# Will this change to a Trainium2 kernel pass its check?

The kernel runs 3 model parts in a row (gptneo, yuan, nllbd) on the 8 cores of one Trainium2 chip. It is written with Tile and Bass and kept as a source tree under src/, which a build step joins into one file. The check builds it, runs it in the instruction-level simulator with the race detector on, and compares the outputs with a reference. The source before the change passes.

## The change

~~~diff
--- a/src/common/exchange.py
+++ b/src/common/exchange.py
@@ -3,8 +3,10 @@
 LANDING = ["g_got", "y0", "y_mix", "y1", "n_got", "n_mixes", "n_parts", "y2"]
 def opened(core, slots):
     return core.tc.collective(replica_groups=[list(range(8))], sems=len(slots), shared_outs=[core.mem[n] for n in LANDING])
-def gather(core, out, own, arrived, sent, pattern):
-    core.cc.remote_dma_broadcast_einops(out, own, remote_sem=core.slot[arrived], local_sem=core.slot[sent], repeat=pattern)
-def scatter(core, out, parts, arrived, sent, pattern, sizes):
-    core.cc.remote_dma_broadcast_einops(out, parts, remote_sem=core.slot[arrived], local_sem=core.slot[sent], rearrange=pattern, sizes=sizes)
+def gather(core, out, own, arrived, sent):
+    slot = core.slot
+    core.cc.remote_dma_broadcast_einops(out, own, remote_sem=slot[arrived], local_sem=slot[sent], repeat="R p f -> S p R f")
+def scatter(core, out, parts, arrived, sent):
+    slot = core.slot
+    core.cc.remote_dma_broadcast_einops(out, parts, remote_sem=slot[arrived], local_sem=slot[sent], rearrange="R p S f -> S p R f")
 
--- /dev/null
+++ b/src/common/products.py
@@ -0,0 +1,10 @@
+def chain(core, acc, pairs, start=True, stop=True):
+    n = len(pairs)
+    for i, (a, b) in enumerate(pairs):
+        x = core.nc.tensor.matmul(acc, a, b, start=start and i == 0, stop=stop and i == n - 1)
+    return x
+def row(core, acc, bias, stop=False):
+    return core.nc.tensor.matmul(acc, core.mem["ones"][0:1, :], bias, start=True, stop=stop)
+def add(core, acc, terms, start=False, stop=False):
+    return chain(core, acc, [(core.mem["ident"], t) for t in terms], start, stop)
+
--- /dev/null
+++ b/src/common/softmax.py
@@ -0,0 +1,10 @@
+from src.common.types import ACT, ALU
+def exponentials(core, out, scores, shift, scale, total):
+    return core.nc.scalar.activation(out, scores, ACT.Exp, bias=shift, scale=scale, accum_out=total)
+def shares(core, parts, total, inverse, sem, at):
+    dve, s = core.nc.vector, core.sem[sem]
+    dve.reciprocal(inverse, total).then_inc(s, 1)
+    dve.wait_ge(s, at + 1)
+    for out, values in parts:
+        dve.tensor_scalar(out, values, inverse, None, ALU.mult).then_inc(s, 1)
+
--- /dev/null
+++ b/src/gptneo/config.py
@@ -0,0 +1,6 @@
+WIDTH = 2048
+HIDDEN = 8192 // 8
+EPS = 1e-5
+BLOCKS = WIDTH // 128
+UNITS = HIDDEN // 128
+
--- a/src/gptneo/norm.py
+++ b/src/gptneo/norm.py
@@ -2,12 +2,13 @@
 from src.common.norm import row_stats
 from src.common.types import ALU
 from src.common.vectors import ROWS, first
+from src.gptneo.config import EPS, WIDTH
 def run(core):
     nc, mem, sem = core.nc, core.mem, core.sem
     pe, act, dve = nc.tensor, nc.scalar, nc.vector
     small, xn = mem["small"], mem["g_xn"]
     dve.wait_ge(sem["g_in"], 16)
-    row_stats(core, mem["g_x"], 2048, 1e-5, small[:, 0:24], small[:, 24:26], small[:, 26:28], "g_norm", 0)
+    row_stats(core, mem["g_x"], WIDTH, EPS, small[:, 0:24], small[:, 24:26], small[:, 26:28], "g_norm", 0)
     dve.wait_ge(sem["g_norm"], 4)
     dve.tensor_scalar(xn, mem["g_x"], small[:, 24:25], small[:, 27:28], ALU.subtract, ALU.mult).then_inc(sem["g_xn"], 1)
     vectors.turn(core)
--- a/src/gptneo/reduce.py
+++ b/src/gptneo/reduce.py
@@ -1,24 +1,22 @@
+from src.common import products
+from src.common.exchange import ARRIVED, gather, scatter
 from src.common.vectors import WIDTHS, first
-from src.common.exchange import ARRIVED, gather, scatter
 def send_parts(core):
     sem, pool = core.sem, core.nc.gpsimd
     pool.wait_ge(sem["g_pa"], 2)
     pool.wait_ge(sem["g_pv"], 2)
-    scatter(core, core.mem["g_got"], core.mem["g_part"], "g_parts", "sent", "R p S f -> S p R f", None)
+    scatter(core, core.mem["g_got"], core.mem["g_part"], "g_parts", "sent")
 def run(core):
     nc, mem, sem = core.nc, core.mem, core.sem
     pe, dve, pool = nc.tensor, nc.vector, nc.gpsimd
-    acc, y0_own, y0 = mem["g_y0"], mem["y0_own"], mem["y0"]
+    acc, at = mem["g_y0"], first(WIDTHS, "gptneo_b_down")
     pe.wait_ge(sem["g_own"], 1)
-    at = first(WIDTHS, "gptneo_b_down")
-    pe.matmul(acc, mem["ident"], mem["x_own"], start=True, stop=False)
-    pe.matmul(acc, mem["ones"][0:1, :], mem["brow"][0:1, at : at + 256], start=False, stop=False)
+    products.row(core, acc, mem["brow"][0:1, at : at + 256])
+    products.add(core, acc, [mem["x_own"]])
     pe.wait_ge(sem["g_parts"], ARRIVED)
-    for r in range(8):
-        i = pe.matmul(acc, mem["ident"], mem["g_got"][:, r], start=False, stop=r == 7)
-    i.then_inc(sem["g_y0p"], 1)
+    products.add(core, acc, [mem["g_got"][:, r] for r in range(8)], stop=True).then_inc(sem["g_y0p"], 1)
     dve.wait_ge(sem["g_y0p"], 1)
-    dve.tensor_copy(y0_own, acc).then_inc(sem["g_y0"], 1)
+    dve.tensor_copy(mem["y0_own"], acc).then_inc(sem["g_y0"], 1)
     pool.wait_ge(sem["g_y0"], 1)
-    gather(core, y0, y0_own, "g_y0_all", "sent", "R p f -> S p R f")
+    gather(core, mem["y0"], mem["y0_own"], "g_y0_all", "sent")
 
--- a/src/nllbd/attend.py
+++ b/src/nllbd/attend.py
@@ -1,22 +1,7 @@
-from src.common.types import ACT, ALU, FREE
 from src.common.exchange import gather
-BLOCKS = (1, 3)
-FLIPPED = (2, 1)
-def queries(core, i):
-    nc, mem, sem = core.nc, core.mem, core.sem
-    pe, act, dve = nc.tensor, nc.scalar, nc.vector
-    if i == 0:
-        pe.wait_ge(sem["mask"], 2)
-        for h in range(2):
-            pe.matmul(mem[f"n_sc{h}"][:, :128], mem["ident"], mem["mask"], start=True, stop=False)
-    pe.wait_ge(sem["n_post"], (2, 6)[i])
-    for b, bank in ((0, "n_qp"), (1, "n_kp"))[: FLIPPED[i]]:
-        pe.transpose(mem[bank], mem["n_out"][:, 128 * b : 128 * b + 128], mem["ident"]).then_inc(sem["n_flip"], 1)
-    act.wait_ge(sem["n_flip"], 2 * i + 1)
-    act.activation(mem["n_qT"], mem["n_qp"], ACT.Copy, scale=0.125).then_inc(sem["n_flipe"], 1)
-    if i == 0:
-        dve.wait_ge(sem["n_flip"], 2)
-        dve.tensor_copy(mem["n_kT"], mem["n_kp"]).then_inc(sem["n_flipe"], 1)
+from src.common.softmax import exponentials, shares
+from src.common.types import FREE
+from src.nllbd.config import BLOCKS
 def run(core, i):
     nc, mem, sem = core.nc, core.mem, core.sem
     pe, act, dve, pool = nc.tensor, nc.scalar, nc.vector, nc.gpsimd
@@ -33,12 +18,11 @@
         dve.reduce_max(small[:, 32 + h : 33 + h], mem[f"n_sc{h}"][:, :n], FREE, negate=True).then_inc(sem["n_max"], 1)
     for h in range(2):
         act.wait_ge(sem["n_max"], 2 * i + h + 1)
-        act.activation(mem["n_p"][:, h, :n], mem[f"n_sc{h}"][:, :n], ACT.Exp, bias=small[:, 32 + h : 33 + h], accum_out=small[:, 34 + h : 35 + h]).then_inc(sem["n_exp"], 1)
+        exponentials(core, mem["n_p"][:, h, :n], mem[f"n_sc{h}"][:, :n], small[:, 32 + h : 33 + h], 1.0, small[:, 34 + h : 35 + h]).then_inc(sem["n_exp"], 1)
     for h in range(2):
         dve.wait_ge(sem["n_exp"], 2 * i + h + 1)
-        dve.reciprocal(small[:, 36 + h : 37 + h], small[:, 34 + h : 35 + h]).then_inc(sem["n_prob"], 1)
-        dve.wait_ge(sem["n_prob"], 4 * i + 2 * h + 1)
-        dve.tensor_scalar(mem["n_pb"][:, h, :n], mem["n_p"][:, h, :n], small[:, 36 + h : 37 + h], None, ALU.mult).then_inc(sem["n_prob"], 1)
+        part = (mem["n_pb"][:, h, :n], mem["n_p"][:, h, :n])
+        shares(core, [part], small[:, 34 + h : 35 + h], small[:, 36 + h : 37 + h], "n_prob", 4 * i + 2 * h)
         pe.wait_ge(sem["n_prob"], 4 * i + 2 * h + 2)
         for c in range(BLOCKS[i]):
             x = pe.transpose(mem[f"n_pt{h}"][:, c, :], mem["n_pb"][:, h, 128 * c : 128 * c + 128], mem["ident"])
@@ -59,5 +43,5 @@
         act.wait_ge(sem["sent"], 96)
     act.copy(mem["n_mix_own"], mem["n_mx"]).then_inc(sem["n_mixe"], 1)
     pool.wait_ge(sem["n_mixe"], i + 1)
-    gather(core, mem["n_mixes"], mem["n_mix_own"], ("n_mix_a", "n_mix_c")[i], "sent", "R p f -> S p R f")
+    gather(core, mem["n_mixes"], mem["n_mix_own"], ("n_mix_a", "n_mix_c")[i], "sent")
 
--- /dev/null
+++ b/src/nllbd/config.py
@@ -0,0 +1,12 @@
+EPS = 1e-5
+SCALE = 0.125
+SITES = ("a", "c", "m")
+WIDTH = {"a": 384, "c": 128, "m": 512}
+COL = {"a": 0, "c": 384, "m": 512}
+BIAS = {"a": "nllbd_b_q", "c": "nllbd_b_cq", "m": "nllbd_b_up"}
+PIECES = (((0, 256), (256, 384)), ((0, 128),), ((0, 256), (256, 512)))
+POSTS = (0, 4, 6, 10)
+US = (0, 2, 3)
+BLOCKS = (1, 3)
+BEFORE = (3, 5, 7)
+
--- a/src/nllbd/ffn.py
+++ b/src/nllbd/ffn.py
@@ -1,7 +1,6 @@
-from src.common.exchange import ARRIVED, gather, scatter
+from src.common.exchange import scatter
 from src.common.stream import RING, RING_NAMES
 from src.common.types import ACT, ALU
-from src.common.vectors import WIDTHS, first
 from src.nllbd.plan import W_DOWN
 def run(core):
     nc, mem, sem = core.nc, core.mem, core.sem
@@ -30,24 +29,5 @@
     dve.tensor_copy(part[:, 512:1024], mem["n_dn1"]).then_inc(sem["n_dnv"], 1)
     pool.wait_ge(sem["n_dna"], 1)
     pool.wait_ge(sem["n_dnv"], 1)
-    scatter(core, mem["n_parts"], mem["n_part"], "n_parts", "sent", "R p S f -> S p R f", None)
-def reduce(core):
-    nc, mem, sem = core.nc, core.mem, core.sem
-    pe, dve, pool = nc.tensor, nc.vector, nc.gpsimd
-    acc, at = mem["n_y"], first(WIDTHS, "nllbd_b_down")
-    pe.wait_ge(sem["n_xc"], 4)
-    pe.matmul(acc, mem["ones"][0:1, :], mem["brow"][0:1, at : at + 128], start=True, stop=False)
-    pe.matmul(acc, mem["ident"], mem["n_x_bf"], start=False, stop=False)
-    pe.wait_ge(sem["n_x"], 2)
-    pe.matmul(acc, mem["ident"], mem["n_x_lo"], start=False, stop=False)
-    pe.wait_ge(sem["n_parts"], ARRIVED)
-    for r in range(8):
-        x = pe.matmul(acc, mem["ident"], mem["n_parts"][:, r, :], start=False, stop=r == 7)
-    x.then_inc(sem["n_y2"], 1)
-    dve.wait_ge(sem["n_y2"], 1)
-    dve.tensor_copy(mem["n_y2_own"], acc).then_inc(sem["n_y2e"], 1)
-    pool.wait_ge(sem["n_y2e"], 1)
-    gather(core, mem["y2"], mem["n_y2_own"], "n_y2_all", "sent", "R p f -> S p R f")
-    dve.wait_ge(sem["n_y2_all"], ARRIVED)
-    pool.wait_ge(sem["sent"], 176)
+    scatter(core, mem["n_parts"], mem["n_part"], "n_parts", "sent")
 
--- a/src/nllbd/norm.py
+++ b/src/nllbd/norm.py
@@ -1,7 +1,7 @@
+from src.common import products
 from src.common.exchange import ARRIVED, gather
 from src.common.types import ACT, ALU, F32
-from src.nllbd.plan import COL, SITES, WIDTH
-BEFORE = (3, 5, 7)
+from src.nllbd.config import BEFORE, COL, EPS, PIECES, POSTS, SITES, US, WIDTH
 def send(core, i, x, x_bf):
     nc, mem, sem = core.nc, core.mem, core.sem
     pe, act, dve, pool = nc.tensor, nc.scalar, nc.vector, nc.gpsimd
@@ -17,10 +17,7 @@
     dve.bn_stats(pay.bitcast(F32)[:, 64:70], x).then_inc(sem["n_pay"], 1)
     pool.wait_ge(sem["n_paye"], i + 1)
     pool.wait_ge(sem["n_pay"], i + 1)
-    gather(core, mem["n_got"].bitcast(F32), pay.bitcast(F32), f"n_pay_{SITES[i]}", "sent", "R p f -> S p R f")
-PIECES = (((0, 256), (256, 384)), ((0, 128),), ((0, 256), (256, 512)))
-POSTS = (0, 4, 6, 10)
-US = (0, 2, 3)
+    gather(core, mem["n_got"].bitcast(F32), pay.bitcast(F32), f"n_pay_{SITES[i]}", "sent")
 def project(core, i):
     nc, mem, sem = core.nc, core.mem, core.sem
     pe, dve, pool = nc.tensor, nc.vector, nc.gpsimd
@@ -30,16 +27,14 @@
     dve.wait_ge(sem[f"n_pay_{site}"], ARRIVED)
     dve.bn_aggr(small[:, 16:18], got.bitcast(F32)[:, :, 64:70]).then_inc(sem["n_stat"], 1)
     dve.wait_ge(sem["n_stat"], 3 * i + 1)
-    dve.tensor_scalar(small[:, 18:19], small[:, 17:18], 1e-5, None, ALU.add).then_inc(sem["n_stat"], 1)
+    dve.tensor_scalar(small[:, 18:19], small[:, 17:18], EPS, None, ALU.add).then_inc(sem["n_stat"], 1)
     pool.wait_ge(sem["n_stat"], 3 * i + 2)
     pool.tensor_tensor(small[:, 19:20], small[:, 18:19], mem["half"], ALU.pow).then_inc(sem["n_stat"], 1)
     pe.wait_ge(sem[f"n_pay_{site}"], ARRIVED)
     dve.wait_ge(sem["n_rowe"], 2 * i + 2)
     for j, (a, b) in enumerate(PIECES[i]):
         at = POSTS[i] + 2 * j
-        for r in range(8):
-            x = pe.matmul(u[j][:, : b - a], got[:, r, 0:128], w[:, r, a:b], start=r == 0, stop=r == 7)
-        x.then_inc(sem["n_u"], 1)
+        products.chain(core, u[j][:, : b - a], [(got[:, r, 0:128], w[:, r, a:b]) for r in range(8)]).then_inc(sem["n_u"], 1)
         dve.wait_ge(sem["n_u"], US[i] + j + 1)
         dve.scalar_tensor_tensor(z[:, a:b], rows[:, 0, a:b], small[:, 16:17], u[j][:, : b - a], ALU.mult, ALU.subtract, reverse1=True).then_inc(sem["n_post"], 1)
         dve.wait_ge(sem["n_post"], at + 1)
--- a/src/nllbd/plan.py
+++ b/src/nllbd/plan.py
@@ -1,16 +1,13 @@
 from src.common.exchange import ARRIVED
+from src.nllbd.config import SITES
 from src.yuan.plan import NEXT, SOURCES
 SEMS = ["n_rows", "n_rowe", "n_mem", "n_meme", "n_pay", "n_payt", "n_paye", "n_payc", "n_stat", "n_u", "n_post"]
 SEMS += ["n_flip", "n_flipe", "n_sc", "n_max", "n_exp", "n_prob", "n_pt", "n_pte", "n_ptv", "n_mix", "n_mixe", "n_x", "n_xc", "n_xs"]
 SEMS += ["n_ht", "n_hida", "n_hidv", "n_dn", "n_dna", "n_dnv", "n_y2", "n_y2e"]
-SITES = ("a", "c", "m")
 SLOTS = [f"n_pay_{s}" for s in SITES] + ["n_mix_a", "n_mix_c", "n_parts", "n_y2_all"]
 MEM, W_CK, W_CV = (SOURCES + i for i in range(3))
 W_QKV, W_CQ = NEXT, NEXT + 4
 W_O, W_UP, W_CO, W_DOWN = (NEXT + i for i in (5, 6, 7, 8))
-WIDTH = {"a": 384, "c": 128, "m": 512}
-COL = {"a": 0, "c": 384, "m": 512}
-BIAS = {"a": "nllbd_b_q", "c": "nllbd_b_cq", "m": "nllbd_b_up"}
 def rows(core, n):
     return core.ins["nllbd_w_" + n][:, :].rearrange("(r p) n -> p r n", p=128)
 def sources(core):
--- a/src/nllbd/prepare.py
+++ b/src/nllbd/prepare.py
@@ -1,6 +1,7 @@
 from src.common.stream import RING, RING_NAMES
 from src.common.vectors import ROWS, WIDTHS, first
-from src.nllbd.plan import BIAS, COL, SITES, W_CQ, W_QKV, W_UP, WIDTH
+from src.nllbd.config import BIAS, COL, SITES, WIDTH
+from src.nllbd.plan import W_CQ, W_QKV, W_UP
 VECTORS = [(f"nllbd_g_{s}", f"nllbd_b_{s}") for s in SITES]
 def row(core, i, j):
     pe, act, mem, sem = core.nc.tensor, core.nc.scalar, core.mem, core.sem
--- /dev/null
+++ b/src/nllbd/queries.py
@@ -0,0 +1,19 @@
+from src.common.types import ACT
+from src.nllbd.config import SCALE
+FLIPPED = (2, 1)
+def run(core, i):
+    nc, mem, sem = core.nc, core.mem, core.sem
+    pe, act, dve = nc.tensor, nc.scalar, nc.vector
+    if i == 0:
+        pe.wait_ge(sem["mask"], 2)
+        for h in range(2):
+            pe.matmul(mem[f"n_sc{h}"][:, :128], mem["ident"], mem["mask"], start=True, stop=False)
+    pe.wait_ge(sem["n_post"], (2, 6)[i])
+    for b, bank in ((0, "n_qp"), (1, "n_kp"))[: FLIPPED[i]]:
+        pe.transpose(mem[bank], mem["n_out"][:, 128 * b : 128 * b + 128], mem["ident"]).then_inc(sem["n_flip"], 1)
+    act.wait_ge(sem["n_flip"], 2 * i + 1)
+    act.activation(mem["n_qT"], mem["n_qp"], ACT.Copy, scale=SCALE).then_inc(sem["n_flipe"], 1)
+    if i == 0:
+        dve.wait_ge(sem["n_flip"], 2)
+        dve.tensor_copy(mem["n_kT"], mem["n_kp"]).then_inc(sem["n_flipe"], 1)
+
--- /dev/null
+++ b/src/nllbd/reduce.py
@@ -0,0 +1,21 @@
+from src.common import products
+from src.common.exchange import ARRIVED, gather
+from src.common.vectors import WIDTHS, first
+def run(core):
+    nc, mem, sem = core.nc, core.mem, core.sem
+    pe, dve, pool = nc.tensor, nc.vector, nc.gpsimd
+    acc, at = mem["n_y"], first(WIDTHS, "nllbd_b_down")
+    pe.wait_ge(sem["n_xc"], 4)
+    products.row(core, acc, mem["brow"][0:1, at : at + 128])
+    products.add(core, acc, [mem["n_x_bf"]])
+    pe.wait_ge(sem["n_x"], 2)
+    products.add(core, acc, [mem["n_x_lo"]])
+    pe.wait_ge(sem["n_parts"], ARRIVED)
+    products.add(core, acc, [mem["n_parts"][:, r, :] for r in range(8)], stop=True).then_inc(sem["n_y2"], 1)
+    dve.wait_ge(sem["n_y2"], 1)
+    dve.tensor_copy(mem["n_y2_own"], acc).then_inc(sem["n_y2e"], 1)
+    pool.wait_ge(sem["n_y2e"], 1)
+    gather(core, mem["y2"], mem["n_y2_own"], "n_y2_all", "sent")
+    dve.wait_ge(sem["n_y2_all"], ARRIVED)
+    pool.wait_ge(sem["sent"], 176)
+
--- a/src/nllbd/residual.py
+++ b/src/nllbd/residual.py
@@ -1,3 +1,4 @@
+from src.common import products
 from src.common.exchange import ARRIVED
 from src.common.stream import RING, RING_NAMES
 from src.common.types import ALU
@@ -6,21 +7,15 @@
 def add(core, i):
     nc, mem, sem = core.nc, core.mem, core.sem
     pe, act, dve = nc.tensor, nc.scalar, nc.vector
-    acc, at = mem["n_y"], first(WIDTHS, ("nllbd_b_o", "nllbd_b_co")[i])
+    acc, load, at = mem["n_y"], (W_O, W_CO)[i], first(WIDTHS, ("nllbd_b_o", "nllbd_b_co")[i])
     pe.wait_ge(sem["n_xc"], 2 * i)
-    pe.matmul(acc, mem["ones"][0:1, :], mem["brow"][0:1, at : at + 128], start=True, stop=False)
-    if i == 0:
-        pe.matmul(acc, mem["ident"], mem["y1_own"][:, 0:128], start=False, stop=False)
-    else:
-        pe.wait_ge(sem["n_x"], 1)
-        pe.matmul(acc, mem["ident"], mem["n_x_bf"], start=False, stop=False)
-        pe.matmul(acc, mem["ident"], mem["n_x_lo"], start=False, stop=False)
-    load = (W_O, W_CO)[i]
+    products.row(core, acc, mem["brow"][0:1, at : at + 128])
+    pe.wait_ge(sem["n_x"], i)
+    products.add(core, acc, [mem["y1_own"][:, 0:128]] if i == 0 else [mem["n_x_bf"], mem["n_x_lo"]])
     pe.wait_ge(sem[RING_NAMES[load % RING]], 16 * (load // RING + 1))
     pe.wait_ge(sem[("n_mix_a", "n_mix_c")[i]], ARRIVED)
-    for r in range(8):
-        x = pe.matmul(acc, mem["n_mixes"][:, r, :], mem[("n_w_o", "n_w_co")[i]][:, r, :], start=False, stop=r == 7)
-    x.then_inc(sem["n_xs"], 1)
+    w = mem[("n_w_o", "n_w_co")[i]]
+    products.chain(core, acc, [(mem["n_mixes"][:, r, :], w[:, r, :]) for r in range(8)], start=False).then_inc(sem["n_xs"], 1)
     act.wait_ge(sem["n_xs"], i + 1)
     act.copy(mem["n_x_bf"], acc).then_inc(sem["n_xc"], 1)
     dve.wait_ge(sem["n_xc"], 2 * i + 1)
--- a/src/schedule.py
+++ b/src/schedule.py
@@ -1,9 +1,10 @@
 from src.common import consts, exchange, stream, vectors, warm
 from src.gptneo import down, norm, reduce, up
 from src.gptneo import plan as gptneo
-from src.nllbd import attend, ffn, prepare, residual, sources
+from src.nllbd import attend, ffn, prepare, queries, residual, sources
 from src.nllbd import norm as norms
 from src.nllbd import plan as nllbd
+from src.nllbd import reduce as total
 from src.yuan import keys, output, project, rotary, scores, softmax, values
 from src.yuan import plan as yuan
 SEMS = consts.NAMES + stream.RING_NAMES + vectors.NAMES + gptneo.SEMS + yuan.SEMS + nllbd.SEMS
@@ -60,7 +61,7 @@
     stream.issue(core, core.nc.scalar, nllbd.late(core, "a"), nllbd.W_O)
     prepare.row(core, 0, 1)
     norms.project(core, 0)
-    attend.queries(core, 0)
+    queries.run(core, 0)
     attend.run(core, 0)
     prepare.row(core, 1, 0)
     prepare.row(core, 1, 1)
@@ -71,7 +72,7 @@
     stream.issue(core, core.nc.scalar, nllbd.late(core, "c"), nllbd.W_CO)
     sources.values(core)
     norms.project(core, 1)
-    attend.queries(core, 1)
+    queries.run(core, 1)
     attend.run(core, 1)
     prepare.row(core, 2, 0)
     warm.run(core, 1, "warm", w)
@@ -84,5 +85,5 @@
     norms.project(core, 2)
     ffn.run(core)
     warm.run(core, 9, "n_rowp", w)
-    ffn.reduce(core)
+    total.run(core)
 
--- /dev/null
+++ b/src/yuan/config.py
@@ -0,0 +1,6 @@
+WIDTH = 2048
+BLOCKS = WIDTH // 128
+EPS = 1e-6
+SCALE = 0.088388348
+SETS, GROUPS, PAIRS = 2, 32, 4
+
--- a/src/yuan/output.py
+++ b/src/yuan/output.py
@@ -1,4 +1,5 @@
 import concourse.bass as bass
+from src.common import products
 from src.common.exchange import ARRIVED, gather
 from src.common.stream import RING, RING_NAMES
 from src.yuan.plan import W_O
@@ -17,14 +18,12 @@
     pe.wait_ge(sem["y_soft"], 16)
     pe.wait_ge(sem["n_ptv"], c)
     pe.wait_ge(sem["y_res"], 1)
-    pe.matmul(acc, mem["ident"], mem["y0_res"][:, c, :], start=True, stop=False)
+    products.add(core, acc, [mem["y0_res"][:, c, :]], start=True)
     pe.wait_ge(sem["y_mixes"], ARRIVED)
-    for k in range(16):
-        i = pe.matmul(acc, mix[:, k // 2, k % 2, :], w[:, k, :], start=False, stop=k == 15)
-    i.then_inc(sem["y_out"], 1)
+    products.chain(core, acc, [(mix[:, k // 2, k % 2, :], w[:, k, :]) for k in range(16)], start=False).then_inc(sem["y_out"], 1)
     dve.wait_ge(sem["y_out"], c + 1)
     dve.tensor_copy(mem["y1_own"][:, 128 * c : 128 * c + 128], acc).then_inc(sem["y_y1"], 1)
 def spread(core):
     core.nc.gpsimd.wait_ge(core.sem["y_y1"], 2)
-    gather(core, core.mem["y1"], core.mem["y1_own"], "y_y1_all", "sent", "R p f -> S p R f")
+    gather(core, core.mem["y1"], core.mem["y1_own"], "y_y1_all", "sent")
 
--- a/src/yuan/project.py
+++ b/src/yuan/project.py
@@ -1,8 +1,9 @@
-from src.common import flip
+from src.common import flip, products
 from src.common.exchange import ARRIVED
 from src.common.stream import RING, RING_NAMES
 from src.common.types import ACT, ALU
 from src.common.vectors import ROWS, first
+from src.yuan.config import BLOCKS, EPS, WIDTH
 from src.yuan.plan import W_QKV
 def run(core):
     nc, mem, sem = core.nc, core.mem, core.sem
@@ -13,7 +14,7 @@
     act.wait_ge(sem["g_y0_all"], ARRIVED)
     act.activation(mem["y_sq"], y0, ACT.Square, accum_out=small[:, 0:1]).then_inc(sem["y_norm"], 1)
     dve.wait_ge(sem["y_norm"], 1)
-    dve.tensor_scalar(small[:, 1:2], small[:, 0:1], 1.0 / 2048, 1e-6, ALU.mult, ALU.add).then_inc(sem["y_norm"], 1)
+    dve.tensor_scalar(small[:, 1:2], small[:, 0:1], 1.0 / WIDTH, EPS, ALU.mult, ALU.add).then_inc(sem["y_norm"], 1)
     pool.wait_ge(sem["y_norm"], 2)
     pool.tensor_tensor(small[:, 2:3], small[:, 1:2], mem["half"], ALU.pow).then_inc(sem["y_norm"], 1)
     for i in (W_QKV, W_QKV + 1):
@@ -22,12 +23,8 @@
     pe.wait_ge(sem["y_hTa"], 2)
     pe.wait_ge(sem["y_hTv"], 2)
     qk, v = mem["y_qk"].rearrange("p a b c -> p (a b c)"), mem["y_v"]
-    for k in range(16):
-        i = pe.matmul(qk, y0T[:, k, :], w[:, k, 0:2, :].rearrange("p a n -> p (a n)"), start=k == 0, stop=k == 15)
-    i.then_inc(sem["y_proj"], 1)
+    products.chain(core, qk, [(y0T[:, k, :], w[:, k, 0:2, :].rearrange("p a n -> p (a n)")) for k in range(BLOCKS)]).then_inc(sem["y_proj"], 1)
     i = W_QKV + 2
     pe.wait_ge(sem[RING_NAMES[i % RING]], 16 * (i // RING + 1))
-    for k in range(16):
-        i = pe.matmul(v, y0T[:, k, :], w[:, k, 2, :], start=k == 0, stop=k == 15)
-    i.then_inc(sem["y_proj"], 1)
+    products.chain(core, v, [(y0T[:, k, :], w[:, k, 2, :]) for k in range(BLOCKS)]).then_inc(sem["y_proj"], 1)
 
--- a/src/yuan/softmax.py
+++ b/src/yuan/softmax.py
@@ -1,5 +1,6 @@
-from src.common.types import ACT, ALU, FREE
-SCALE = 0.088388348
+from src.common.softmax import exponentials, shares
+from src.common.types import ALU, FREE
+from src.yuan.config import SCALE
 def run(core, s):
     nc, mem, sem = core.nc, core.mem, core.sem
     act, dve = nc.scalar, nc.vector
@@ -17,12 +18,9 @@
     dve.wait_ge(soft, at + 2)
     dve.tensor_scalar(small[:, 5:6], small[:, 4:5], -SCALE, None, ALU.mult).then_inc(soft, 1)
     act.wait_ge(soft, at + 3)
-    act.activation(p[:, 0:129], row[:, 0:129], ACT.Exp, bias=small[:, 5:6], scale=SCALE, accum_out=small[:, 6:7]).then_inc(sem["y_exp"], 1)
+    exponentials(core, p[:, 0:129], row[:, 0:129], small[:, 5:6], SCALE, small[:, 6:7]).then_inc(sem["y_exp"], 1)
     dve.wait_ge(sem["y_exp"], s + 1)
-    dve.reciprocal(small[:, 7:8], small[:, 6:7]).then_inc(soft, 1)
-    dve.wait_ge(soft, at + 4)
-    dve.tensor_scalar(pb, p[:, 0:128], small[:, 7:8], None, ALU.mult).then_inc(soft, 1)
-    dve.tensor_scalar(small[:, 8:9], p[:, 128:129], small[:, 7:8], None, ALU.mult).then_inc(soft, 1)
+    shares(core, [(pb, p[:, 0:128]), (small[:, 8:9], p[:, 128:129])], small[:, 6:7], small[:, 7:8], "y_soft", at + 3)
     dve.wait_ge(soft, at + 5)
     dve.transpose(pt.rearrange("p j g -> p (j g)"), pb).then_inc(soft, 1)
     dve.wait_ge(soft, at + 7)
--- a/src/yuan/values.py
+++ b/src/yuan/values.py
@@ -26,5 +26,5 @@
 def send(core):
     core.nc.gpsimd.wait_ge(core.sem["y_mix"], 2)
     own = core.mem["y_mix_own"].rearrange("p h b -> p (h b)")
-    gather(core, core.mem["y_mix"].rearrange("p r h b -> p r (h b)"), own, "y_mixes", "sent", "R p f -> S p R f")
+    gather(core, core.mem["y_mix"].rearrange("p r h b -> p r (h b)"), own, "y_mixes", "sent")
 
~~~

## Review

The diff drops the pattern and sizes arguments of gather and scatter, moves constants out of nllbd/plan.py, nllbd/norm.py, nllbd/attend.py and yuan/softmax.py into config files, and moves functions. Which files in src/nllbd call these helpers or import the moved names?

~~~text
$ grep -rnE 'gather\(|scatter\(|^from|^import|queries|ffn\.|BEFORE' src/nllbd
src/nllbd/norm.py:1:from src.common.exchange import ARRIVED, gather
src/nllbd/norm.py:2:from src.common.types import ACT, ALU, F32
src/nllbd/norm.py:3:from src.nllbd.plan import COL, SITES, WIDTH
src/nllbd/norm.py:4:BEFORE = (3, 5, 7)
src/nllbd/norm.py:12:        eng.wait_ge(sem["sent"], 16 * BEFORE[i])
src/nllbd/norm.py:20:    gather(core, mem["n_got"].bitcast(F32), pay.bitcast(F32), f"n_pay_{SITES[i]}", "sent", "R p f -> S p R f")
src/nllbd/sources.py:1:from src.common.stream import RING, RING_NAMES
src/nllbd/sources.py:2:from src.common.vectors import WIDTHS, first
src/nllbd/sources.py:3:from src.nllbd.plan import MEM, W_CK, W_CV
src/nllbd/plan.py:1:from src.common.exchange import ARRIVED
src/nllbd/plan.py:2:from src.yuan.plan import NEXT, SOURCES
src/nllbd/ffn.py:1:from src.common.exchange import ARRIVED, gather, scatter
src/nllbd/ffn.py:2:from src.common.stream import RING, RING_NAMES
src/nllbd/ffn.py:3:from src.common.types import ACT, ALU
src/nllbd/ffn.py:4:from src.common.vectors import WIDTHS, first
src/nllbd/ffn.py:5:from src.nllbd.plan import W_DOWN
src/nllbd/ffn.py:33:    scatter(core, mem["n_parts"], mem["n_part"], "n_parts", "sent", "R p S f -> S p R f", None)
src/nllbd/ffn.py:50:    gather(core, mem["y2"], mem["n_y2_own"], "n_y2_all", "sent", "R p f -> S p R f")
src/nllbd/prepare.py:1:from src.common.stream import RING, RING_NAMES
src/nllbd/prepare.py:2:from src.common.vectors import ROWS, WIDTHS, first
src/nllbd/prepare.py:3:from src.nllbd.plan import BIAS, COL, SITES, W_CQ, W_QKV, W_UP, WIDTH
src/nllbd/attend.py:1:from src.common.types import ACT, ALU, FREE
src/nllbd/attend.py:2:from src.common.exchange import gather
src/nllbd/attend.py:5:def queries(core, i):
src/nllbd/attend.py:62:    gather(core, mem["n_mixes"], mem["n_mix_own"], ("n_mix_a", "n_mix_c")[i], "sent", "R p f -> S p R f")
src/nllbd/residual.py:1:from src.common.exchange import ARRIVED
src/nllbd/residual.py:2:from src.common.stream import RING, RING_NAMES
src/nllbd/residual.py:3:from src.common.types import ALU
src/nllbd/residual.py:4:from src.common.vectors import WIDTHS, first
src/nllbd/residual.py:5:from src.nllbd.plan import W_CO, W_O
~~~

In src/nllbd the importers of names moved out of plan.py are norm.py and prepare.py, both edited by the diff; sources.py imports MEM, W_CK and W_CV, which stay. The diff leaves attend.py with FREE, BLOCKS, gather, exponentials and shares. Does the body of attend.py use ACT or ALU outside the replaced lines, and do its n_prob counts hold with shares at 4 * i + 2 * h?

~~~text
$ cat -n src/nllbd/attend.py | sed -n '5,63p'
5	def queries(core, i):
6	    nc, mem, sem = core.nc, core.mem, core.sem
7	    pe, act, dve = nc.tensor, nc.scalar, nc.vector
8	    if i == 0:
9	        pe.wait_ge(sem["mask"], 2)
10	        for h in range(2):
11	            pe.matmul(mem[f"n_sc{h}"][:, :128], mem["ident"], mem["mask"], start=True, stop=False)
12	    pe.wait_ge(sem["n_post"], (2, 6)[i])
13	    for b, bank in ((0, "n_qp"), (1, "n_kp"))[: FLIPPED[i]]:
14	        pe.transpose(mem[bank], mem["n_out"][:, 128 * b : 128 * b + 128], mem["ident"]).then_inc(sem["n_flip"], 1)
15	    act.wait_ge(sem["n_flip"], 2 * i + 1)
16	    act.activation(mem["n_qT"], mem["n_qp"], ACT.Copy, scale=0.125).then_inc(sem["n_flipe"], 1)
17	    if i == 0:
18	        dve.wait_ge(sem["n_flip"], 2)
19	        dve.tensor_copy(mem["n_kT"], mem["n_kp"]).then_inc(sem["n_flipe"], 1)
20	def run(core, i):
21	    nc, mem, sem = core.nc, core.mem, core.sem
22	    pe, act, dve, pool = nc.tensor, nc.scalar, nc.vector, nc.gpsimd
23	    n, kT, small = 128 * BLOCKS[i], mem[("n_kT", "n_ckT")[i]], mem["small"]
24	    value = (lambda c: mem["n_out"][:, 256:384]) if i == 0 else (lambda c: mem["n_cv"][:, c, :])
25	    pe.wait_ge(sem["n_flipe"], (2, 3)[i])
26	    if i == 1:
27	        pe.wait_ge(sem["n_meme"], 5)
28	    for h in range(2):
29	        hs = slice(64 * h, 64 * h + 64)
30	        pe.matmul(mem[f"n_sc{h}"][:, :n], mem["n_qT"][hs, :], kT[hs, :], start=i == 1, stop=True).then_inc(sem["n_sc"], 1)
31	    for h in range(2):
32	        dve.wait_ge(sem["n_sc"], 2 * i + h + 1)
33	        dve.reduce_max(small[:, 32 + h : 33 + h], mem[f"n_sc{h}"][:, :n], FREE, negate=True).then_inc(sem["n_max"], 1)
34	    for h in range(2):
35	        act.wait_ge(sem["n_max"], 2 * i + h + 1)
36	        act.activation(mem["n_p"][:, h, :n], mem[f"n_sc{h}"][:, :n], ACT.Exp, bias=small[:, 32 + h : 33 + h], accum_out=small[:, 34 + h : 35 + h]).then_inc(sem["n_exp"], 1)
37	    for h in range(2):
38	        dve.wait_ge(sem["n_exp"], 2 * i + h + 1)
39	        dve.reciprocal(small[:, 36 + h : 37 + h], small[:, 34 + h : 35 + h]).then_inc(sem["n_prob"], 1)
40	        dve.wait_ge(sem["n_prob"], 4 * i + 2 * h + 1)
41	        dve.tensor_scalar(mem["n_pb"][:, h, :n], mem["n_p"][:, h, :n], small[:, 36 + h : 37 + h], None, ALU.mult).then_inc(sem["n_prob"], 1)
42	        pe.wait_ge(sem["n_prob"], 4 * i + 2 * h + 2)
43	        for c in range(BLOCKS[i]):
44	            x = pe.transpose(mem[f"n_pt{h}"][:, c, :], mem["n_pb"][:, h, 128 * c : 128 * c + 128], mem["ident"])
45	        x.then_inc(sem["n_pt"], 1)
46	    act.wait_ge(sem["n_pt"], 2 * i + 1)
47	    act.copy(mem["n_pT"][:, 0, : BLOCKS[i], :], mem["n_pt0"][:, : BLOCKS[i], :]).then_inc(sem["n_pte"], 1)
48	    dve.wait_ge(sem["n_pt"], 2 * i + 2)
49	    dve.tensor_copy(mem["n_pT"][:, 1, : BLOCKS[i], :], mem["n_pt1"][:, : BLOCKS[i], :]).then_inc(sem["n_ptv"], 1)
50	    pe.wait_ge(sem["n_post"], (4, 6)[i])
51	    for h in range(2):
52	        hs = slice(64 * h, 64 * h + 64)
53	        pe.wait_ge(sem[("n_pte", "n_ptv")[h]], i + 1)
54	        for c in range(BLOCKS[i]):
55	            x = pe.matmul(mem["n_mx"][hs, :], value(c)[:, hs], mem["n_pT"][:, h, c, :], start=c == 0, stop=c == BLOCKS[i] - 1)
56	    x.then_inc(sem["n_mix"], 1)
57	    act.wait_ge(sem["n_mix"], i + 1)
58	    if i == 1:
59	        act.wait_ge(sem["sent"], 96)
60	    act.copy(mem["n_mix_own"], mem["n_mx"]).then_inc(sem["n_mixe"], 1)
61	    pool.wait_ge(sem["n_mixe"], i + 1)
62	    gather(core, mem["n_mixes"], mem["n_mix_own"], ("n_mix_a", "n_mix_c")[i], "sent", "R p f -> S p R f")
~~~

attend.run uses ACT and ALU in lines 36 and 41 alone of its printed body, both replaced, shares keeps the n_prob wait for 4 * i + 2 * h + 1, and the wait for + 2 stays in attend.py. Over the whole of src, which calls of gather and scatter remain, and does anything import a removed name?

~~~text
$ grep -rnE '[^_]gather\(|scatter\(|import .*(SCALE|BIAS|COL|WIDTH|SITES|BEFORE|PIECES|gather)|common import|(nllbd|yuan|gptneo) import|n_x"\]|SETS|GROUPS' src
src/main.py:3:from src.common import exchange
src/gptneo/norm.py:1:from src.common import flip, vectors
src/gptneo/reduce.py:1:from src.common.vectors import WIDTHS, first
src/gptneo/reduce.py:2:from src.common.exchange import ARRIVED, gather, scatter
src/gptneo/reduce.py:7:    scatter(core, core.mem["g_got"], core.mem["g_part"], "g_parts", "sent", "R p S f -> S p R f", None)
src/gptneo/reduce.py:23:    gather(core, y0, y0_own, "g_y0_all", "sent", "R p f -> S p R f")
src/gptneo/up.py:3:from src.common.vectors import WIDTHS, first
src/nllbd/norm.py:1:from src.common.exchange import ARRIVED, gather
src/nllbd/norm.py:3:from src.nllbd.plan import COL, SITES, WIDTH
src/nllbd/norm.py:20:    gather(core, mem["n_got"].bitcast(F32), pay.bitcast(F32), f"n_pay_{SITES[i]}", "sent", "R p f -> S p R f")
src/nllbd/sources.py:2:from src.common.vectors import WIDTHS, first
src/nllbd/ffn.py:1:from src.common.exchange import ARRIVED, gather, scatter
src/nllbd/ffn.py:4:from src.common.vectors import WIDTHS, first
src/nllbd/ffn.py:33:    scatter(core, mem["n_parts"], mem["n_part"], "n_parts", "sent", "R p S f -> S p R f", None)
src/nllbd/ffn.py:41:    pe.wait_ge(sem["n_x"], 2)
src/nllbd/ffn.py:50:    gather(core, mem["y2"], mem["n_y2_own"], "n_y2_all", "sent", "R p f -> S p R f")
src/nllbd/prepare.py:2:from src.common.vectors import ROWS, WIDTHS, first
src/nllbd/prepare.py:3:from src.nllbd.plan import BIAS, COL, SITES, W_CQ, W_QKV, W_UP, WIDTH
src/nllbd/attend.py:2:from src.common.exchange import gather
src/nllbd/attend.py:62:    gather(core, mem["n_mixes"], mem["n_mix_own"], ("n_mix_a", "n_mix_c")[i], "sent", "R p f -> S p R f")
src/nllbd/residual.py:4:from src.common.vectors import WIDTHS, first
src/nllbd/residual.py:15:        pe.wait_ge(sem["n_x"], 1)
src/nllbd/residual.py:27:    dve.tensor_copy(mem["n_x"], acc).then_inc(sem["n_xc"], 1)
src/nllbd/residual.py:31:    dve.tensor_tensor(mem["n_x_lo"], mem["n_x"], mem["n_x_bf"], ALU.subtract).then_inc(sem["n_x"], 1)
src/schedule.py:1:from src.common import consts, exchange, stream, vectors, warm
src/schedule.py:2:from src.gptneo import down, norm, reduce, up
src/schedule.py:3:from src.gptneo import plan as gptneo
src/schedule.py:4:from src.nllbd import attend, ffn, prepare, residual, sources
src/schedule.py:5:from src.nllbd import norm as norms
src/schedule.py:6:from src.nllbd import plan as nllbd
src/schedule.py:7:from src.yuan import keys, output, project, rotary, scores, softmax, values
src/schedule.py:8:from src.yuan import plan as yuan
src/schedule.py:69:    norms.send(core, 1, mem["n_x"], mem["n_x_bf"])
src/schedule.py:79:    norms.send(core, 2, mem["n_x"], mem["n_x_bf"])
src/common/exchange.py:6:def gather(core, out, own, arrived, sent, pattern):
src/common/exchange.py:8:def scatter(core, out, parts, arrived, sent, pattern, sizes):
src/build.py:3:The modules import each other as usual, by full path: "from src.common.arena import place", "from src.common import arena".
src/yuan/output.py:2:from src.common.exchange import ARRIVED, gather
src/yuan/output.py:29:    gather(core, core.mem["y1"], core.mem["y1_own"], "y_y1_all", "sent", "R p f -> S p R f")
src/yuan/values.py:1:from src.common.exchange import gather
(42 lines in all)
~~~

The diff adds three files named config.py, a reduce.py in nllbd beside that of gptneo and a common softmax.py beside yuan/softmax.py, which all enter one joined file. How does src/build.py join the modules, and does it keep equal names such as WIDTH, EPS, run and add apart per module?

~~~text
$ cat -n src/build.py | sed -n '1,80p'
1	"""Joins the modules under src/ into the graded kernel file: python src/build.py [output file].
2	
3	The modules import each other as usual, by full path: "from src.common.arena import place", "from src.common import arena".
4	The walk starts at src/main.py. In the joined file each module's top-level names get the module's path as a prefix, so two
5	modules may use the same name. Not supported: "import *", imports of src modules inside a function, look-ups of a
6	module's names by string (globals(), getattr on a module), assignments to another module's names.
7	"""
8	import ast
9	import json
10	import sys
11	from pathlib import Path
12	
13	SRC = Path(__file__).resolve().parent
14	NAME = (SRC / "NAME").read_text().strip()
15	FUNCS = (ast.FunctionDef, ast.AsyncFunctionDef, ast.Lambda)
16	COMPS = (ast.ListComp, ast.SetComp, ast.DictComp, ast.GeneratorExp)
17	
18	
19	def path_of(module):
20	    return SRC.parent / (module.replace(".", "/") + ".py")
21	
22	
23	def bound(nodes):
24	    """Names that these statements bind in their own scope."""
25	    out, todo = set(), list(nodes)
26	    while todo:
27	        n = todo.pop()
28	        if isinstance(n, (ast.FunctionDef, ast.AsyncFunctionDef, ast.ClassDef)):
29	            out.add(n.name)
30	        elif isinstance(n, (ast.Import, ast.ImportFrom)):
31	            out |= {(a.asname or a.name).split(".")[0] for a in n.names}
32	        elif isinstance(n, COMPS):
33	            todo += [x for x in ast.walk(n) if isinstance(x, ast.NamedExpr)]
34	        elif not isinstance(n, ast.Lambda):
35	            if isinstance(n, ast.Name) and not isinstance(n.ctx, ast.Load):
36	                out.add(n.id)
37	            if isinstance(n, (ast.ExceptHandler, ast.MatchAs, ast.MatchStar)) and n.name:
38	                out.add(n.name)
39	            todo += ast.iter_child_nodes(n)
40	    return out
41	
42	
43	class Module:
44	    def __init__(self, name):
45	        self.name, self.text = name, path_of(name).read_text()
46	        self.tree = ast.parse(self.text, str(path_of(name)))
47	        self.prefix = "" if name == "src.main" else name.removeprefix("src.").replace(".", "_") + "__"
48	        self.names, self.modules, self.drop, self.edits, self.strong, self.futures = {}, {}, [], [], set(), []
49	        for n in ast.walk(self.tree):
50	            ours = isinstance(n, ast.ImportFrom) and (n.level or (n.module or "").split(".")[0] == "src")
51	            ours = ours or isinstance(n, ast.Import) and any(a.name.split(".")[0] == "src" for a in n.names)
52	            if ours and (n not in self.tree.body or getattr(n, "level", 0)):
53	                sys.exit(f"{path_of(name)}:{n.lineno}: import src modules at the top of the file, by full path")
54	            if ours:
55	                self.drop.append(n)
56	                for a in n.names:
57	                    if isinstance(n, ast.Import):
58	                        if not a.asname:
59	                            sys.exit(f"{path_of(name)}:{n.lineno}: write 'import {a.name} as x'")
60	                        self.modules[a.asname] = a.name
61	                    elif path_of(f"{n.module}.{a.name}").exists():
62	                        self.modules[a.asname or a.name] = f"{n.module}.{a.name}"
63	                    else:
64	                        self.names[a.asname or a.name] = (n.module, a.name, n.lineno)
65	            elif isinstance(n, ast.ImportFrom) and n.module == "__future__":
66	                self.drop.append(n)
67	        self.own = bound(n for n in self.tree.body if n not in self.drop)
68	        self.imports = list(dict.fromkeys([m for m, _, _ in self.names.values()] + list(self.modules.values())))
69	
70	    def resolve(self, name, at):
71	        if name in self.own:
72	            return self.name, self.prefix + name
73	        if name not in self.names:
74	            sys.exit(f"{at}: {self.name} has no name {name}")
75	        module, there, line = self.names[name]
76	        return load(module).resolve(there, f"{path_of(self.name)}:{line}")
77	
78	    def edit(self, line, col, old, new):
79	        if new != old:
80	            self.edits.append((line, col, old, new))
~~~

build.py lines 44 to 76 resolve each name through its own module, and line 47 gives each module except src.main a path prefix, so equal names in the config files stay apart. In yuan/softmax.py the diff makes shares take the fixed name "y_soft" and the count at + 3. Which semaphore is soft in yuan/softmax.py, what is at for each s, and do the counts of later waits still hold?

~~~text
$ cat -n src/yuan/softmax.py | sed -n '1,40p'
1	from src.common.types import ACT, ALU, FREE
2	SCALE = 0.088388348
3	def run(core, s):
4	    nc, mem, sem = core.nc, core.mem, core.sem
5	    act, dve = nc.scalar, nc.vector
6	    sc, row, p, pb, pt, small = (mem[n] for n in (f"y_sc{s}", "y_s", "y_p", "y_pb", "y_pt", "small"))
7	    at, soft = 8 * s, sem["y_soft"]
8	    dve.wait_ge(sem["y_sn"], 1)
9	    dve.scalar_tensor_tensor(p[:, 0:128], mem["y_sn"][:, s, :], 1.0, mem["ident"], ALU.mult, ALU.mult, accum_out=row[:, 128:129])
10	    dve.wait_ge(sem["y_sc"], 32 * s + 32)
11	    for i in range(4):
12	        quad = slice(32 * i, 32 * i + 32)
13	        x = dve.tensor_copy(row[quad, 0:128].rearrange("p (j c) -> p j c", j=4), sc[quad, :, i, :])
14	    x.then_inc(soft, 1)
15	    dve.wait_ge(soft, at + 1)
16	    dve.reduce_max(small[:, 4:5], row[:, 0:129], FREE).then_inc(soft, 1)
17	    dve.wait_ge(soft, at + 2)
18	    dve.tensor_scalar(small[:, 5:6], small[:, 4:5], -SCALE, None, ALU.mult).then_inc(soft, 1)
19	    act.wait_ge(soft, at + 3)
20	    act.activation(p[:, 0:129], row[:, 0:129], ACT.Exp, bias=small[:, 5:6], scale=SCALE, accum_out=small[:, 6:7]).then_inc(sem["y_exp"], 1)
21	    dve.wait_ge(sem["y_exp"], s + 1)
22	    dve.reciprocal(small[:, 7:8], small[:, 6:7]).then_inc(soft, 1)
23	    dve.wait_ge(soft, at + 4)
24	    dve.tensor_scalar(pb, p[:, 0:128], small[:, 7:8], None, ALU.mult).then_inc(soft, 1)
25	    dve.tensor_scalar(small[:, 8:9], p[:, 128:129], small[:, 7:8], None, ALU.mult).then_inc(soft, 1)
26	    dve.wait_ge(soft, at + 5)
27	    dve.transpose(pt.rearrange("p j g -> p (j g)"), pb).then_inc(soft, 1)
28	    dve.wait_ge(soft, at + 7)
29	    dve.wait_ge(sem["zeros"], 1)
30	    for i in range(4):
31	        quad = slice(32 * i, 32 * i + 32)
32	        x = dve.tensor_copy(mem["y_px"][quad, s, :, :, i], pt[quad].rearrange("p j g -> p g j"))
33	    x.then_inc(soft, 1)
34	def new_value(core, s):
35	    pe, dve, mem, sem = core.nc.tensor, core.nc.vector, core.mem, core.sem
36	    dve.wait_ge(sem["y_soft"], 8 * s + 8)
37	    dve.wait_ge(sem["y_pn"], s)
38	    dve.tensor_scalar(mem["y_diag"], mem["ident"], mem["small"][:, 8:9], None, ALU.mult).then_inc(sem["y_dg"], 1)
39	    pe.wait_ge(sem["y_dg"], s + 1)
40	    pe.matmul(mem["y_pn"], mem["ones"], mem["y_diag"], start=True, stop=True).then_inc(sem["y_pn"], 1)
~~~

The diff edits the imports of ffn.py, dropping ARRIVED, gather, WIDTHS and first, and moves reduce out. Does the body of ffn.run use any dropped name, and does the moved reduce keep every wait and operand of the old lines 34 to 52?

~~~text
$ cat -n src/nllbd/ffn.py | sed -n '1,53p'
1	from src.common.exchange import ARRIVED, gather, scatter
2	from src.common.stream import RING, RING_NAMES
3	from src.common.types import ACT, ALU
4	from src.common.vectors import WIDTHS, first
5	from src.nllbd.plan import W_DOWN
6	def run(core):
7	    nc, mem, sem = core.nc, core.mem, core.sem
8	    pe, act, dve, pool = nc.tensor, nc.scalar, nc.vector, nc.gpsimd
9	    for c in range(2):
10	        pe.wait_ge(sem["n_post"], 8 + 2 * c)
11	        for m in range(2):
12	            block = mem["n_out"][:, 256 * c + 128 * m : 256 * c + 128 * m + 128]
13	            x = pe.transpose(mem[f"n_htp{c}"][:, m, :], block, mem["ident"])
14	        x.then_inc(sem["n_ht"], 1)
15	    act.wait_ge(sem["n_ht"], 1)
16	    act.activation(mem["n_hidT"][:, 0:2, :], mem["n_htp0"], ACT.Relu).then_inc(sem["n_hida"], 1)
17	    dve.wait_ge(sem["n_ht"], 2)
18	    dve.tensor_scalar(mem["n_hidT"][:, 2:4, :], mem["n_htp1"], 0.0, None, ALU.max).then_inc(sem["n_hidv"], 1)
19	    pe.wait_ge(sem[RING_NAMES[W_DOWN % RING]], 16 * (W_DOWN // RING + 1))
20	    for m in range(4):
21	        pe.wait_ge(sem["n_hida" if m < 2 else "n_hidv"], 1)
22	        for n in range(2):
23	            x = pe.matmul(mem[f"n_dn{n}"], mem["n_hidT"][:, m, :], mem["n_w_down"][:, m, 512 * n : 512 * n + 512], start=m == 0, stop=m == 3)
24	            if m == 3:
25	                x.then_inc(sem["n_dn"], 1)
26	    part = mem["n_part"].rearrange("p s f -> p (s f)")
27	    act.wait_ge(sem["n_dn"], 1)
28	    act.copy(part[:, 0:512], mem["n_dn0"]).then_inc(sem["n_dna"], 1)
29	    dve.wait_ge(sem["n_dn"], 2)
30	    dve.tensor_copy(part[:, 512:1024], mem["n_dn1"]).then_inc(sem["n_dnv"], 1)
31	    pool.wait_ge(sem["n_dna"], 1)
32	    pool.wait_ge(sem["n_dnv"], 1)
33	    scatter(core, mem["n_parts"], mem["n_part"], "n_parts", "sent", "R p S f -> S p R f", None)
34	def reduce(core):
35	    nc, mem, sem = core.nc, core.mem, core.sem
36	    pe, dve, pool = nc.tensor, nc.vector, nc.gpsimd
37	    acc, at = mem["n_y"], first(WIDTHS, "nllbd_b_down")
38	    pe.wait_ge(sem["n_xc"], 4)
39	    pe.matmul(acc, mem["ones"][0:1, :], mem["brow"][0:1, at : at + 128], start=True, stop=False)
40	    pe.matmul(acc, mem["ident"], mem["n_x_bf"], start=False, stop=False)
41	    pe.wait_ge(sem["n_x"], 2)
42	    pe.matmul(acc, mem["ident"], mem["n_x_lo"], start=False, stop=False)
43	    pe.wait_ge(sem["n_parts"], ARRIVED)
44	    for r in range(8):
45	        x = pe.matmul(acc, mem["ident"], mem["n_parts"][:, r, :], start=False, stop=r == 7)
46	    x.then_inc(sem["n_y2"], 1)
47	    dve.wait_ge(sem["n_y2"], 1)
48	    dve.tensor_copy(mem["n_y2_own"], acc).then_inc(sem["n_y2e"], 1)
49	    pool.wait_ge(sem["n_y2e"], 1)
50	    gather(core, mem["y2"], mem["n_y2_own"], "n_y2_all", "sent", "R p f -> S p R f")
51	    dve.wait_ge(sem["n_y2_all"], ARRIVED)
52	    pool.wait_ge(sem["sent"], 176)
~~~

The diff makes residual.add wait for n_x at count i, which is zero for i = 0, before the sum of y1_own. Does the old code have other zero-count waits there, and which increments of n_x and n_xc stand around the moved wait?

~~~text
$ cat -n src/nllbd/residual.py | sed -n '1,33p'
1	from src.common.exchange import ARRIVED
2	from src.common.stream import RING, RING_NAMES
3	from src.common.types import ALU
4	from src.common.vectors import WIDTHS, first
5	from src.nllbd.plan import W_CO, W_O
6	def add(core, i):
7	    nc, mem, sem = core.nc, core.mem, core.sem
8	    pe, act, dve = nc.tensor, nc.scalar, nc.vector
9	    acc, at = mem["n_y"], first(WIDTHS, ("nllbd_b_o", "nllbd_b_co")[i])
10	    pe.wait_ge(sem["n_xc"], 2 * i)
11	    pe.matmul(acc, mem["ones"][0:1, :], mem["brow"][0:1, at : at + 128], start=True, stop=False)
12	    if i == 0:
13	        pe.matmul(acc, mem["ident"], mem["y1_own"][:, 0:128], start=False, stop=False)
14	    else:
15	        pe.wait_ge(sem["n_x"], 1)
16	        pe.matmul(acc, mem["ident"], mem["n_x_bf"], start=False, stop=False)
17	        pe.matmul(acc, mem["ident"], mem["n_x_lo"], start=False, stop=False)
18	    load = (W_O, W_CO)[i]
19	    pe.wait_ge(sem[RING_NAMES[load % RING]], 16 * (load // RING + 1))
20	    pe.wait_ge(sem[("n_mix_a", "n_mix_c")[i]], ARRIVED)
21	    for r in range(8):
22	        x = pe.matmul(acc, mem["n_mixes"][:, r, :], mem[("n_w_o", "n_w_co")[i]][:, r, :], start=False, stop=r == 7)
23	    x.then_inc(sem["n_xs"], 1)
24	    act.wait_ge(sem["n_xs"], i + 1)
25	    act.copy(mem["n_x_bf"], acc).then_inc(sem["n_xc"], 1)
26	    dve.wait_ge(sem["n_xc"], 2 * i + 1)
27	    dve.tensor_copy(mem["n_x"], acc).then_inc(sem["n_xc"], 1)
28	def keep(core, i):
29	    dve, mem, sem = core.nc.vector, core.mem, core.sem
30	    dve.wait_ge(sem["n_xc"], 2 * i + 2)
31	    dve.tensor_tensor(mem["n_x_lo"], mem["n_x"], mem["n_x_bf"], ALU.subtract).then_inc(sem["n_x"], 1)
~~~

The earlier grep showed norm.py as the reader of COL, SITES and WIDTH together with prepare.py. The diff moves PIECES, POSTS and US into a config file and drives the u products through products.chain. Do the bodies of send and project keep the same waits, the sent count of line 12 among them?

~~~text
$ cat -n src/nllbd/norm.py | sed -n '1,54p'
1	from src.common.exchange import ARRIVED, gather
2	from src.common.types import ACT, ALU, F32
3	from src.nllbd.plan import COL, SITES, WIDTH
4	BEFORE = (3, 5, 7)
5	def send(core, i, x, x_bf):
6	    nc, mem, sem = core.nc, core.mem, core.sem
7	    pe, act, dve, pool = nc.tensor, nc.scalar, nc.vector, nc.gpsimd
8	    pay = mem["n_pay"]
9	    for eng in (pe, dve):
10	        eng.wait_ge(*((sem["y_y1"], 1) if i == 0 else (sem["n_xc"], 2 * i - (eng is pe))))
11	    for eng in (act, dve):
12	        eng.wait_ge(sem["sent"], 16 * BEFORE[i])
13	    pe.transpose(mem["n_payp"], x_bf, mem["ident"]).then_inc(sem["n_payt"], 1)
14	    act.wait_ge(sem["gown"], 1)
15	    act.wait_ge(sem["n_payt"], i + 1)
16	    act.activation(pay[:, 0:128], mem["n_payp"], ACT.Copy, scale=mem["gown"][:, i : i + 1]).then_inc(sem["n_paye"], 1)
17	    dve.bn_stats(pay.bitcast(F32)[:, 64:70], x).then_inc(sem["n_pay"], 1)
18	    pool.wait_ge(sem["n_paye"], i + 1)
19	    pool.wait_ge(sem["n_pay"], i + 1)
20	    gather(core, mem["n_got"].bitcast(F32), pay.bitcast(F32), f"n_pay_{SITES[i]}", "sent", "R p f -> S p R f")
21	PIECES = (((0, 256), (256, 384)), ((0, 128),), ((0, 256), (256, 512)))
22	POSTS = (0, 4, 6, 10)
23	US = (0, 2, 3)
24	def project(core, i):
25	    nc, mem, sem = core.nc, core.mem, core.sem
26	    pe, dve, pool = nc.tensor, nc.vector, nc.gpsimd
27	    site = SITES[i]
28	    got, small, u, z = mem["n_got"], mem["small"], (mem["n_u0"], mem["n_u1"]), mem["n_z"]
29	    w, rows = mem[("n_w_qkv", "n_w_cq", "n_w_up")[i]], mem["n_rows"][:, :, COL[site] : COL[site] + WIDTH[site]]
30	    dve.wait_ge(sem[f"n_pay_{site}"], ARRIVED)
31	    dve.bn_aggr(small[:, 16:18], got.bitcast(F32)[:, :, 64:70]).then_inc(sem["n_stat"], 1)
32	    dve.wait_ge(sem["n_stat"], 3 * i + 1)
33	    dve.tensor_scalar(small[:, 18:19], small[:, 17:18], 1e-5, None, ALU.add).then_inc(sem["n_stat"], 1)
34	    pool.wait_ge(sem["n_stat"], 3 * i + 2)
35	    pool.tensor_tensor(small[:, 19:20], small[:, 18:19], mem["half"], ALU.pow).then_inc(sem["n_stat"], 1)
36	    pe.wait_ge(sem[f"n_pay_{site}"], ARRIVED)
37	    dve.wait_ge(sem["n_rowe"], 2 * i + 2)
38	    for j, (a, b) in enumerate(PIECES[i]):
39	        at = POSTS[i] + 2 * j
40	        for r in range(8):
41	            x = pe.matmul(u[j][:, : b - a], got[:, r, 0:128], w[:, r, a:b], start=r == 0, stop=r == 7)
42	        x.then_inc(sem["n_u"], 1)
43	        dve.wait_ge(sem["n_u"], US[i] + j + 1)
44	        dve.scalar_tensor_tensor(z[:, a:b], rows[:, 0, a:b], small[:, 16:17], u[j][:, : b - a], ALU.mult, ALU.subtract, reverse1=True).then_inc(sem["n_post"], 1)
45	        dve.wait_ge(sem["n_post"], at + 1)
46	        dve.wait_ge(sem["n_stat"], 3 * i + 3)
47	        dve.scalar_tensor_tensor(mem["n_out"][:, a:b], z[:, a:b], small[:, 19:20], rows[:, 1, a:b], ALU.mult, ALU.add).then_inc(sem["n_post"], 1)
~~~

The diff changes schedule.py to call queries.run and total.run in place of attend.queries and ffn.reduce. In which order do the phases run, is a phase absent from or shifted in that order, and does any local name there hide the new module names queries or total?

~~~text
$ cat -n src/schedule.py | sed -n '8,87p'
8	from src.yuan import plan as yuan
9	SEMS = consts.NAMES + stream.RING_NAMES + vectors.NAMES + gptneo.SEMS + yuan.SEMS + nllbd.SEMS
10	SLOTS = exchange.SLOTS + gptneo.SLOTS + yuan.SLOTS + nllbd.SLOTS
11	def run(core):
12	    gptneo.load_input(core)
13	    vectors.load(core)
14	    mem, sync = core.mem, core.nc.sync
15	    stream.issue(core, sync, gptneo.stream(core), gptneo.UP)
16	    stream.issue(core, sync, yuan.stream(core, sync.partition_id(), nllbd.sources(core), nllbd.projections(core)), gptneo.END)
17	    consts.build(core)
18	    pid = core.nc.gpsimd.partition_id()
19	    norm.run(core)
20	    gptneo.own_input(core, pid)
21	    vectors.own_gains(core, pid)
22	    consts.build_late(core)
23	    up.run(core)
24	    vectors.spread_turns(core)
25	    down.run(core)
26	    reduce.send_parts(core)
27	    keys.transpose(core, range(0, 8))
28	    reduce.run(core)
29	    output.residual(core, pid)
30	    keys.transpose(core, range(8, 16))
31	    warm.run(core, 16, "y_sc0", mem["y_k0"][:, 0, :])
32	    project.run(core)
33	    rotary.turn(core)
34	    rotary.flip(core)
35	    for n in range(16, 32):
36	        scores.cached(core, 0, [2 * n - 32, 2 * n - 31])
37	        keys.transpose(core, [n])
38	    scores.new(core)
39	    rotary.expand(core, 1)
40	    softmax.run(core, 0)
41	    scores.cached(core, 1, range(16))
42	    softmax.new_value(core, 0)
43	    sources.flip(core)
44	    scores.cached(core, 1, range(16, 32))
45	    sources.keys(core)
46	    values.run(core, 0, range(2))
47	    softmax.run(core, 1)
48	    values.close(core, 0)
49	    softmax.new_value(core, 1)
50	    values.run(core, 1, range(3))
51	    values.close(core, 1)
52	    values.send(core)
53	    prepare.row(core, 0, 0)
54	    warm.run(core, 3, "warm", core.mem["y_v1"][:, 0, :])
55	    output.run(core, 0)
56	    norms.send(core, 0, core.mem["y1_own"][:, 0:128], core.mem["y1_own"][:, 0:128])
57	def decode(core):
58	    mem = core.mem
59	    w = mem["n_w_qkv"].rearrange("p r n -> p (r n)")[:, 0:512]
60	    stream.issue(core, core.nc.scalar, nllbd.late(core, "a"), nllbd.W_O)
61	    prepare.row(core, 0, 1)
62	    norms.project(core, 0)
63	    attend.queries(core, 0)
64	    attend.run(core, 0)
65	    prepare.row(core, 1, 0)
66	    prepare.row(core, 1, 1)
67	    output.run(core, 1)
68	    residual.add(core, 0)
69	    norms.send(core, 1, mem["n_x"], mem["n_x_bf"])
70	    residual.keep(core, 0)
71	    stream.issue(core, core.nc.scalar, nllbd.late(core, "c"), nllbd.W_CO)
72	    sources.values(core)
73	    norms.project(core, 1)
74	    attend.queries(core, 1)
75	    attend.run(core, 1)
76	    prepare.row(core, 2, 0)
77	    warm.run(core, 1, "warm", w)
78	    residual.add(core, 1)
79	    norms.send(core, 2, mem["n_x"], mem["n_x_bf"])
80	    output.spread(core)
81	    residual.keep(core, 1)
82	    prepare.row(core, 2, 1)
83	    warm.run(core, 3, "warm", w)
84	    norms.project(core, 2)
85	    ffn.run(core)
86	    warm.run(core, 9, "n_rowp", w)
87	    ffn.reduce(core)
~~~

The softmax counts at + 4 and + 5 are intact, ffn.run uses no dropped name, a zero-count wait already stands at residual.py line 10, the waits in the norm bodies are unchanged and total.run is, by the diff, in the last place. The sent count of norm.py line 12 is not decided by those lines, but the gather order is unchanged. Who else uses WIDTH, COL, BIAS, PIECES, POSTS or US, and how is core.mem built?

~~~text
$ grep -rnE '\b(WIDTH|COL|BIAS|SITES|PIECES|POSTS|US|BEFORE)\b|mem\[[a-z_.]+\] =|mem = |class .*(Core|Mem)|__getitem__|core = |SimpleNamespace|gather\(' src
src/main.py:17:    core = Core(tc, ins, schedule.SEMS)
src/main.py:18:    mem = core.mem
src/gptneo/reduce.py:23:    gather(core, y0, y0_own, "g_y0_all", "sent", "R p f -> S p R f")
src/nllbd/norm.py:3:from src.nllbd.plan import COL, SITES, WIDTH
src/nllbd/norm.py:4:BEFORE = (3, 5, 7)
src/nllbd/norm.py:12:        eng.wait_ge(sem["sent"], 16 * BEFORE[i])
src/nllbd/norm.py:20:    gather(core, mem["n_got"].bitcast(F32), pay.bitcast(F32), f"n_pay_{SITES[i]}", "sent", "R p f -> S p R f")
src/nllbd/norm.py:21:PIECES = (((0, 256), (256, 384)), ((0, 128),), ((0, 256), (256, 512)))
src/nllbd/norm.py:22:POSTS = (0, 4, 6, 10)
src/nllbd/norm.py:23:US = (0, 2, 3)
src/nllbd/norm.py:27:    site = SITES[i]
src/nllbd/norm.py:29:    w, rows = mem[("n_w_qkv", "n_w_cq", "n_w_up")[i]], mem["n_rows"][:, :, COL[site] : COL[site] + WIDTH[site]]
src/nllbd/norm.py:38:    for j, (a, b) in enumerate(PIECES[i]):
src/nllbd/norm.py:39:        at = POSTS[i] + 2 * j
src/nllbd/norm.py:43:        dve.wait_ge(sem["n_u"], US[i] + j + 1)
src/nllbd/plan.py:6:SITES = ("a", "c", "m")
src/nllbd/plan.py:7:SLOTS = [f"n_pay_{s}" for s in SITES] + ["n_mix_a", "n_mix_c", "n_parts", "n_y2_all"]
src/nllbd/plan.py:11:WIDTH = {"a": 384, "c": 128, "m": 512}
src/nllbd/plan.py:12:COL = {"a": 0, "c": 384, "m": 512}
src/nllbd/plan.py:13:BIAS = {"a": "nllbd_b_q", "c": "nllbd_b_cq", "m": "nllbd_b_up"}
src/nllbd/ffn.py:50:    gather(core, mem["y2"], mem["n_y2_own"], "n_y2_all", "sent", "R p f -> S p R f")
src/nllbd/prepare.py:3:from src.nllbd.plan import BIAS, COL, SITES, W_CQ, W_QKV, W_UP, WIDTH
src/nllbd/prepare.py:4:VECTORS = [(f"nllbd_g_{s}", f"nllbd_b_{s}") for s in SITES]
src/nllbd/prepare.py:7:    site = SITES[i]
src/nllbd/prepare.py:8:    w, ps, cols = mem[("n_w_qkv", "n_w_cq", "n_w_up")[i]], mem["n_rowp"][:, : WIDTH[site]], slice(COL[site], COL[site] + WIDTH[site])
src/nllbd/prepare.py:19:        b = first(WIDTHS, BIAS[site])
src/nllbd/prepare.py:20:        x = pe.matmul(ps, mem["ones"][0:1, :], mem["brow"][0:1, b : b + WIDTH[site]], start=False, stop=True)
src/nllbd/attend.py:62:    gather(core, mem["n_mixes"], mem["n_mix_own"], ("n_mix_a", "n_mix_c")[i], "sent", "R p f -> S p R f")
src/schedule.py:58:    mem = core.mem
src/common/warm.py:4:    pe, mem = core.nc.tensor, core.mem
src/common/core.py:2:class Core:
src/common/core.py:5:        self.mem = Memory(tc.nc)
src/common/memory.py:3:class Memory:
src/common/memory.py:9:    def __getitem__(self, name):
src/common/exchange.py:6:def gather(core, out, own, arrived, sent, pattern):
src/yuan/output.py:29:    gather(core, core.mem["y1"], core.mem["y1_own"], "y_y1_all", "sent", "R p f -> S p R f")
src/yuan/values.py:29:    gather(core, core.mem["y_mix"].rearrange("p r h b -> p r (h b)"), own, "y_mixes", "sent", "R p f -> S p R f")
~~~

The grep listed the users of the names it asked for, norm.py, plan.py and prepare.py, and each is edited by the diff; core.mem is a Memory with __getitem__ in src/common/memory.py. The changed gptneo reduce looks up y0 and y0_own later than before. Does a lookup place or release memory, so that the later lookup could change addresses?

~~~text
$ cat -n src/common/memory.py | sed -n '1,50p'
1	from src.common.arena import PSUM, SBUF, TOP
2	from src.common.types import F32, U8
3	class Memory:
4	    def __init__(self, nc):
5	        self.nc, self.placed = nc, {}
6	        slab = nc.alloc_sbuf_tensor("arena", [128, TOP], U8)
7	        self.base = nc.lookup_mls(slab).memorylocations[0].addr
8	        self.banks = [nc.alloc_psum_tensor(f"bank{i}", [128, 512], F32) for i in range(8)]
9	    def __getitem__(self, name):
10	        if name not in self.placed:
11	            if name in SBUF:
12	                at, shape, dtype = SBUF[name]
13	                self.placed[name] = self.nc.alloc_sbuf_tensor_at(name, [128, *shape], dtype, offset=self.base + at)[:]
14	            else:
15	                self.placed[name] = self.in_bank(*PSUM[name])
16	        return self.placed[name]
17	    def in_bank(self, bank, shape, dtype):
18	        flat = self.banks[bank][:]
19	        flat = flat if dtype == F32 else flat.bitcast(dtype)
20	        n = 1
21	        for d in shape:
22	            n *= d
23	        dims = "abc"[: len(shape)]
24	        sizes = dict(zip(dims, shape))
25	        return flat[:, :n].rearrange(f"p ({' '.join(dims)}) -> p {' '.join(dims)}", **sizes)
~~~

Memory places each tile from the fixed SBUF or PSUM table on first lookup, so the later lookup moves no address. Two defaults are open: scatter no longer passes sizes=None, and exponentials passes scale=1.0 where attend.py passed no scale. What defaults do remote_dma_broadcast_einops and activation declare for sizes, repeat, rearrange and scale?

~~~text
$ grep -rnE 'def remote_dma_broadcast_einops|^ +(sizes|repeat|rearrange) ?:.*=|^ +scale ?: ?.*= ?1|def activation\(' lib/concourse
(library or docs, not printed)
~~~

The library declares sizes, repeat and rearrange with the default None in bass.py lines 811 to 825 and tile.py lines 952 to 962, so the shorter scatter is equal. The grep showed no default for scale in activation of bass_core_rust.pyi, so that stays open; 1.0 is likely the default. Does the changed kernel build, run and match the reference?

## Verdict

1. The change moves constants and functions, adds products.py and softmax.py helpers, and swaps two matmuls in gptneo/reduce.py.
2. Names: build.py lines 44 to 76 prefix names per module; the last grep over src shows norm.py, plan.py and prepare.py as users of the constants it asked for, and the diff edits each. The bodies of ffn.run and attend.run need no dropped name.
3. Semaphore counts: yuan/softmax.py lines 22 to 28 waited for at + 4, + 5 and + 7; shares with at + 3 gives the same increments. attend.py lines 39 to 42 likewise keep 4 * i + 2 * h + 1 and + 2.
4. residual.py: for i = 1 the wait for n_x at 1 still precedes n_x_lo. For i = 0 the wait is for 0, as line 10 already does for n_xc.
5. gptneo/reduce.py: the bias row now opens the sum and x_own follows. Both stay on the tensor engine behind g_own, and g_parts still precedes g_got. One start and one stop remain; rounding may differ slightly.
6. Memory: memory.py lines 9 to 16 place tiles from fixed tables, so a later lookup moves nothing.
7. Exchange: patterns are equal and sizes defaults to None in tile.py line 962. Gather order is unchanged, so the sent counts hold.
8. Open: the default scale of activation was not printed. It weighs most, but 1.0 is likely the default, which leaves the exponentials equal.

Forecast: passes.

## The check

~~~text
tile_stack_gptneo_yuan_nllbd.py: 40 modules, 1114 lines
Relative error of output 0 in the simulator: 2.730e-03
Relative error of output 1 in the simulator: 3.998e-03
Relative error of output 2 in the simulator: 6.328e-03
1 passed
~~~

## What the pass rests on

The check passed with relative errors of 2.730e-03, 3.998e-03 and 6.328e-03; that run does not show the default scale. The wait in shares between the reciprocal and its multiplications is the one wait that both softmaxes now share. Do the pages in docs say whether two accesses of one engine need a semaphore between them?

~~~text
$ grep -rnE 'same engine|same-engine|RaceCondition|race detector|pipelin' docs
(library or docs, not printed)
~~~

Line 325 of docs/trainium-docs/engines/02-vector-engine.md reports a measurement on trn2, in the default relaxed ordering mode and with no semaphore between two consecutive Vector instructions: a one-column result of tensor_reduce, taken by the next instruction as its per-partition scalar, was read stale. In shares, inverse is written by a reciprocal and used in the same way. Does the kernel fail when the wait between the reciprocal and the multiplications is taken away?

In src/common/softmax.py, shares has the Vector engine write the reciprocal of the sum into inverse and then read inverse as the per-partition scalar of each multiplication. The wait for at + 1 on the caller's semaphore is what makes the reciprocal's write complete before that read. Without the wait, the race detector should name the reciprocal and the first tensor_scalar as an unordered write and read of small, most likely columns 7 to 8 of the first Yuan softmax.

~~~diff
--- a/src/common/softmax.py
+++ b/src/common/softmax.py
@@ -4,7 +4,6 @@
 def shares(core, parts, total, inverse, sem, at):
     dve, s = core.nc.vector, core.sem[sem]
     dve.reciprocal(inverse, total).then_inc(s, 1)
-    dve.wait_ge(s, at + 1)
     for out, values in parts:
         dve.tensor_scalar(out, values, inverse, None, ALU.mult).then_inc(s, 1)
 
~~~

A data race: the race detector should stop the run with RaceCondition on the Vector engine, between the reciprocal and the tensor_scalar of shares, likely in the first Yuan softmax.

~~~text
tile_stack_gptneo_yuan_nllbd.py: 40 modules, 1113 lines
E   concourse.bass_interp.WorkerRaceCondition: Worker process crashed during simulation: 1 (exit code 1), 2 (exit code 1), 3 (exit code 1), 4 (exit code 1), 5 (exit code 1), 6 (exit code 1), 7 (exit code 1), 8 (exit code 1)
E   Worker 1 raised bass_rust.RaceCondition: Single-core race (core 0)
E   READ(timed_kernel/small_215) without proper synchronization with prior op WRITE(timed_kernel/small_215) which is DVE instruction #77, but this READ is only synchronized with DVE instructions through #76.
E   Prior Instruction I-1090 : DVE Reciprocal wait:S[y_exp]>=1 out=[dt.float32@timed_kernel/small_215_set+7:[[40, 128], [1, 1]]] in=[dt.float32@timed_kernel/small_215_set+6:[[40, 128], [1, 1]]]  update:S[y_soft]++1 layer=timed_kernel
E   Current Instruction I-1091 : DVE TensorScalarPtr out=[dt.bfloat16@timed_kernel/y_pb_1074_set:[[128, 128], [1, 128]]] in=[dt.float32@timed_kernel/y_p_1073_set:[[132, 128], [1, 128]], dt.float32@timed_kernel/small_215_set+7:[[40, 128], [1, 1]]] op0=AluOpType.mult reverse0=False op1=AluOpType.bypass reverse1=False apply_transpose=False is_tensor_scalar_addr=False is_scalar_tensor_tensor=False is_tensor_tensor_scan=False negate_second_output=False  update:S[y_soft]++1 layer=timed_kernel
E   Prior WRITE AP: PhysicalAccessPattern(ap=[[40, 128], [1, 1]], offset=7, dtype=dt.float32, dynamic_ap_info=None, memref='timed_kernel/small_215', memsetref='timed_kernel/small_215_set', shape_register=None, bass_ap=None)
E   Current READ AP: PhysicalAccessPattern(ap=[[40, 128], [1, 1]], offset=7, dtype=dt.float32, dynamic_ap_info=None, memref='timed_kernel/small_215', memsetref='timed_kernel/small_215_set', shape_register=None, bass_ap=None)
E   Shadow view of prior WRITE:792
E   Shadow view of current READ:792
E   Prior Instruction Traceback:
E     File "test_sim_stack_gptneo_yuan_nllbd.py", line 1161, in test_tile_stack_gptneo_yuan_nllbd
E       _rtest()
E     File "test_sim_stack_gptneo_yuan_nllbd.py", line 867, in test_tile_stack_gptneo_yuan_nllbd
E       _ret = tile_stack_gptneo_yuan_nllbd_kernel(tc, ins, outs)
E     File "src/main.py:22, in tile_stack_gptneo_yuan_nllbd_kernel
E       schedule__run(core)
E     File "src/schedule.py:41, in schedule__run
E       yuan_softmax__run(core, 0)
E     File "src/yuan/softmax.py:23, in yuan_softmax__run
E       common_softmax__shares(core, [(pb, p[:, 0:128]), (small[:, 8:9], p[:, 128:129])], small[:, 6:7], small[:, 7:8], "y_soft", at + 3)
E     File "src/common/softmax.py:6, in common_softmax__shares
E       dve.reciprocal(inverse, total).then_inc(s, 1)
E   Current Instruction Traceback:
E     File "test_sim_stack_gptneo_yuan_nllbd.py", line 1161, in test_tile_stack_gptneo_yuan_nllbd
E       _rtest()
E     File "test_sim_stack_gptneo_yuan_nllbd.py", line 867, in test_tile_stack_gptneo_yuan_nllbd
E       _ret = tile_stack_gptneo_yuan_nllbd_kernel(tc, ins, outs)
E     File "src/main.py:22, in tile_stack_gptneo_yuan_nllbd_kernel
E       schedule__run(core)
E     File "src/schedule.py:41, in schedule__run
E       yuan_softmax__run(core, 0)
E     File "src/yuan/softmax.py:23, in yuan_softmax__run
E       common_softmax__shares(core, [(pb, p[:, 0:128]), (small[:, 8:9], p[:, 128:129])], small[:, 6:7], small[:, 7:8], "y_soft", at + 3)
E     File "src/common/softmax.py:8, in common_softmax__shares
E       dve.tensor_scalar(out, values, inverse, None, common_types__ALU.mult).then_inc(s, 1)
E   caused by RuntimeError: in instruction I-1091: OpDebugInfo(OpDebugInfoData { op_name: None, tensorizer_id: None, filename: Some("tile_stack_gptneo_yuan_nllbd.py"), lineno: Some(436), bass_funcname: Some("common_softmax__shares"), kernel_name: Some("test_tile_stack_gptneo_yuan_nllbd:timed_kernel"), 
E   (The other workers' errors are in this exception's `raised`, and on stderr.)
1 failed
~~~

## Why

The changed kernel passed with the wait in shares kept. In src/common/softmax.py, shares issues the reciprocal into inverse, waits for at + 1, and then issues tensor_scalar reading inverse. Called with "y_soft" and at + 3, this is the old wait for at + 4 in src/yuan/softmax.py. With that line removed, the run stopped with RaceCondition: tensor_scalar read column 7 of small synchronized only through DVE instruction #76, while the reciprocal was #77, in the Yuan call at s = 0. The runs do not isolate the n_prob wait, the swapped products in src/gptneo/reduce.py or the explicit scale of 1.0.

In the first Yuan softmax, a reciprocal and the multiplication reading its result on the same Vector engine held with a semaphore wait between them and raced without it.

Read before the verdict: src/nllbd/attend.py:5-63, src/build.py:1-80, src/yuan/softmax.py:1-40, src/nllbd/ffn.py:1-53, src/nllbd/residual.py:1-33, src/nllbd/norm.py:1-54, src/schedule.py:8-87, src/common/memory.py:1-50.
